# Will this change to a Trainium2 kernel pass its check?

The kernel runs 3 model parts in a row (qwen306, citri, f5) on the 8 cores of one Trainium2 chip. It is written with Tile and Bass and kept as a source tree under src/, which a build step joins into one file. The check builds it, runs it in the instruction-level simulator with the race detector on, and compares the outputs with a reference. The source before the change passes.

## The change

~~~diff
--- a/src/citri/config.py
+++ b/src/citri/config.py
@@ -8,6 +8,6 @@
 POSITIONS = 640
 EPS = 1e-6
 AHEAD = (3, 7)
-WARM = {"pool": (2, 4), "gate": (0, 6)}
+WARM = {"pool": (0, 2), "gate": (0, 6)}
 EDGE = 52
 
--- a/src/citri/gate.py
+++ b/src/citri/gate.py
@@ -27,15 +27,11 @@
         for i in range(CT):
             m = self.k.nc.tensor.matmul(self.acc, t["g16"][:, i : i + 1].to_broadcast([128, 128]), t[f"cy{i // 3}"][:, i % 3, :], start=False, stop=i == CT - 1)
         s.ends_at(s.pe(m), self.k.arena.psum[0], *(t[x] for x in ("cx0", "cx1", "cy0", "cy1", "g16", "dg1")), self.k.consts.ones)
-def gate(k, b, fill, during=None, behind=None):
+def gate(k, b, fill, behind=None):
     nc, t, c, ar = k.nc, k.t, k.consts, k.arena
     n = COLS[b]
     with Section(k, f"citri_gate{b}") as s:
-        if b:
-            during(s)
-            x, yb, rest = t["x1"][:, :, 2 : 2 + n], t["yb"][:, :, 0:n], t["cen"][:, :, 0:n]
-            ready = s.dve(nc.vector.tensor_tensor(out=rest, in0=yb, in1=x, op=ALU.add))
-        else:
+        if b == 0:
             last_column(k, s, 1)
             ahead = Ahead(k, s)
             s.sp.need(ahead.conv(0))
@@ -49,7 +45,10 @@
         z = ar.bank(4)[0:96, 16:17]
         s.dve.need(s.pe(chain(s, z, [(cols(w.t, i, 96), t["pool16"][:, i : i + 1]) for i in range(CT)])))
         m = s.dve(nc.vector.tensor_scalar(out=t["z16"][0:96, :], in0=z, scalar1=c.col(f"b_sq{b}")[0:96, :], scalar2=0.0, op0=ALU.add, op1=ALU.max))
-        if b == 0:
+        if b:
+            x, yb, rest = t["x1"][:, :, 2 : 2 + n], t["yb"][:, :, 0:n], t["cen"][:, :, 0:n]
+            ready = s.dve(nc.vector.tensor_tensor(out=rest, in0=yb, in1=x, op=ALU.add))
+        else:
             ahead.conv(1)
         s.pe.need(m)
         gate, at = ar.bank(4)[:, 24:30], c.where[f"b_ex{b}"][1]
--- a/src/f5/attention.py
+++ b/src/f5/attention.py
@@ -3,7 +3,7 @@
 from src.common.norm import rstd_diagonal, spread
 from src.common.order import Section
 from src.common.warm import warm
-from src.f5.setup import scale_weights
+from src.f5.setup import prepare, scale_weights
 from src.f5.config import EPS, KT, QT, SCALE, WARM, source
 ALU, ACT = mybir.AluOpType, mybir.ActivationFunctionType
 def centre(k):
@@ -14,17 +14,18 @@
 def norm(k, rows, fill):
     nc, f, ar = k.nc, k.f, k.arena
     with Section(k, "f5_norm") as s:
-        k.late.project(s, "up", 2, 4)
+        biases = prepare(k, s)
         sq = s.act(nc.scalar.activation(f["sq"][:, 0:6, :], f["hS"][:], ACT.Square))
         rest = rstd_diagonal(k, s, [f["sq"][:, i % 6, :] for i in range(KT)], [sq] * KT, 64, 1.0, EPS, 7, f["rs"], f["dg"])
         next(rest)
-        k.late.product(s, 2, 4)
-        take = rows(s)
+        biases()
+        k.late.project(s, "up", 2, 4)
         wide, m = spread(k, s, f["dg"], 64, 7, next(rest))
         s.act.need(m)
         m = s.act(nc.scalar.copy(f["rsS"][:], wide))
         s.ends_at(m, f["rsS"], f["sq"], ar.psum[3], f["hS"])
-        take()
+        k.late.product(s, 2, 4)
+        rows(s)()
         nc.scalar.preload_act_table(ACT.Exp)
         marks = [s.dve(nc.vector.tensor_scalar(out=f["xb"][:, i, :], in0=k.t["y1T"][:, source(i), 0:64], scalar1=f["mb"][:, i : i + 1], scalar2=None, op0=ALU.add)) for i in range(KT)]
         s.ends_at(marks[-1], f["xb"], f["mb"], k.t["y1T"])
--- a/src/f5/setup.py
+++ b/src/f5/setup.py
@@ -67,11 +67,14 @@
     for j in range(3):
         m = chain(s, acc[:, j : j + 1], [(cols(w[:, kk, :], j), f["sh16"][:, kk : kk + 1]) for kk in range(KT)])
     shifted = s.pe(m)
-    s.dve.need(derived(k, s), shifted)
-    for j, (n, scale) in enumerate((("q", 1.0), ("k", SCALE), ("v", 1.0))):
-        m = s.dve(nc.vector.tensor_scalar(out=f["bias"][:, j : j + 1], in0=acc[:, j : j + 1], scalar1=c.col(f"f5_b_{n}"), scalar2=scale, op0=ALU.add, op1=ALU.mult))
-    s.ends_at(m, f["bias"], k.arena.psum[1], c.cols[2])
+    derived(k, s)
     s.ends_at(shifted, f["sh16"], item.t)
+    def biases():
+        s.dve.need(shifted)
+        for j, (n, scale) in enumerate((("q", 1.0), ("k", SCALE), ("v", 1.0))):
+            m = s.dve(nc.vector.tensor_scalar(out=f["bias"][:, j : j + 1], in0=acc[:, j : j + 1], scalar1=c.col(f"f5_b_{n}"), scalar2=scale, op0=ALU.add, op1=ALU.mult))
+        s.ends_at(m, f["bias"], k.arena.psum[1], c.cols[2])
+    return biases
 def scale_weights(k, s):
     nc, f, m = k.nc, k.f, None
     item = k.stream.use(s, "fqkv")[0]
--- a/src/qwen306/late.py
+++ b/src/qwen306/late.py
@@ -37,11 +37,12 @@
     def product(self, s, g, bank):
         hid = self.k.q["hidL"]
         self.need(s, s.dve, ("up", g), ("silu", g))
-        m = s.dve(self.k.nc.vector.scalar_tensor_tensor(out=hid[:, 4 * g : 4 * g + 4, :].rearrange("p k n -> p (k n)"), in0=self.sil(g)[:], scalar=0.5, in1=self.four(bank), op0=ALU.mult, op1=ALU.mult))
+        m = self.mark(s, ("product", g), s.dve(self.k.nc.vector.scalar_tensor_tensor(out=hid[:, 4 * g : 4 * g + 4, :].rearrange("p k n -> p (k n)"), in0=self.sil(g)[:], scalar=0.5, in1=self.four(bank), op0=ALU.mult, op1=ALU.mult)))
         s.ends_at(m, hid, self.sil(g), self.k.arena.psum[bank // 2])
         return m
     def down(self, s, half, bank):
         k, hid = self.k, self.k.q["hidL"]
+        self.need(s, s.pe, ("product", 2))
         items = [k.stream.use(s, f"down{j}")[0].t for j in range(HT // 4)]
         for i in range(4):
             pairs = [(cols(blocks(items[kk // 4], 4)[:, kk % 4, :], 4 * half + i), hid[:, kk, :]) for kk in range(HT)]
--- a/src/schedule.py
+++ b/src/schedule.py
@@ -70,7 +70,7 @@
         block(k, 1)
         k.stream.fill("fwo1")
         sums(k, x)
-        gate(k, 1, None, lambda s: setup.prepare(k, s), lambda s, i, ready: setup.mean(k, s, i, ready))
+        gate(k, 1, None, lambda s, i, ready: setup.mean(k, s, i, ready))
         f5_attention.centre(k)
         x.gather_each(entry[0], sem=1)
         f5_attention.norm(k, lambda s: citri_output.own_rows(k, s), "fup3")
~~~

## Review

The change moves prepare from the gate section into f5_norm, splits the bias step off, and changes WARM and the late marks. This look opens src/f5/setup.py: what do prepare, mean and derived read, write and release?

~~~text
$ cat -n src/f5/setup.py | sed -n '1,80p'
1	from concourse import mybir
2	from src.common.mm import blocks, chain, cols, turn_blocks
3	from src.f5.config import GATE_A, GATE_M, KT, SCALE, SCALE_A, SCALE_M, SHIFT_A
4	ALU, ACT = mybir.AluOpType, mybir.ActivationFunctionType
5	def load(k, s):
6	    for j, n in enumerate(("f5_cos", "f5_sin")):
7	        m = s.dma(k.loads[2], k.f["cnat"][:, j], k.ins[n].rearrange("(i p) f -> p i f", p=128))
8	    s.ends_at(m, k.f["cnat"])
9	def tables(k, s):
10	    nc, f, ar = k.nc, k.f, k.arena
11	    a = s.pool(nc.gpsimd.memset(f["turn"][:], 0.0))
12	    b = s.pool(nc.gpsimd.memset(f["spread"][:], 0.0))
13	    s.pool.need(a, b)
14	    for odd, fill in ((1, 1.0), (0, -1.0)):
15	        half = f["turn"][:].rearrange("p (i e) -> p i e", e=2)[:, :, odd]
16	        turn = s.pool(nc.gpsimd.affine_select(out=half, in_=half, pattern=[[-2, 64]], compare_op=ALU.not_equal, fill=fill, base=odd - 1, channel_multiplier=1))
17	    wide = f["spread"][:].rearrange("p (h i e) -> p h i e", h=2, e=2)
18	    spread = s.pool(nc.gpsimd.affine_select(out=wide, in_=wide, pattern=[[0, 2], [-1, 32], [0, 2]], compare_op=ALU.not_equal, fill=1.0, base=0, channel_multiplier=1))
19	    s.dve.need(s.pe(turn_blocks(s, ar.bank16(7), [f["cnat"][:, j, i, :] for j in range(2) for i in range(4)])))
20	    m = s.dve(nc.vector.tensor_copy(f["c32"][:].rearrange("p j n -> p (j n)"), ar.bank16(7)[0:32, :]))
21	    for j, n in enumerate(("cosT", "sinT")):
22	        yield
23	        s.pe.need(m, spread)
24	        s.dve.need(s.pe(nc.tensor.matmul(ar.bank(7), f["spread"][:], f["c32"][:, j, :], start=True, stop=True)))
25	        m = s.dve(nc.vector.tensor_copy(f[n][:], ar.bank(7)))
26	    s.ends_at(turn, f["turn"])
27	    s.ends_at(m, f["spread"], f["cnat"], f["c32"], f["cosT"], f["sinT"], ar.psum[3])
28	def silu_cond(k, s):
29	    nc, f, cond = k.nc, k.f, k.consts.span("f5_cond")
30	    m = s.act(nc.scalar.activation(f["th"][:], cond, ACT.Tanh, scale=0.5))
31	    s.dve.need(m)
32	    m = s.dve(nc.vector.scalar_tensor_tensor(out=f["th"][:], in0=f["th"][:], scalar=1.0, in1=cond, op0=ALU.add, op1=ALU.mult))
33	    s.dve.need(m)
34	    m = s.dve(nc.vector.tensor_scalar(out=f["sc16"][:], in0=f["th"][:], scalar1=0.5, scalar2=None, op0=ALU.mult))
35	    s.ends_at(m, f["th"], f["sc16"], k.consts.cols[2])
36	    return m
37	def modulate(k, s, acc, ready):
38	    f = k.f
39	    s.pe.need(ready)
40	    w = [k.stream.use(s, f"fmod{j}") for j in range(2)]
41	    s.pe.need(*[loaded for _, loaded in w])
42	    for i in range(6):
43	        m = chain(s, acc[:, i : i + 1], [(cols(blocks(w[kk // 4][0].t, 4)[:, kk % 4, :], i), f["sc16"][:, kk : kk + 1]) for kk in range(KT)])
44	    last = s.pe(m)
45	    for j in range(2):
46	        k.stream.free(s, f"fmod{j}", last)
47	    s.ends_at(last, f["sc16"])
48	    return last
49	def keep(k, s, acc, done):
50	    s.dve.need(done)
51	    m = s.dve(k.nc.vector.tensor_tensor(out=k.f["modS"][:], in0=acc, in1=k.consts.span("f5_b_mod"), op=ALU.add))
52	    s.ends_at(m, k.f["modS"], k.consts.cols[2])
53	    return m
54	def derived(k, s):
55	    nc, f, c = k.nc, k.f, k.consts
56	    for j, (scale, gate, bias) in enumerate(((SCALE_A, GATE_A, "f5_b_o"), (SCALE_M, GATE_M, "f5_b_down"))):
57	        nc.vector.tensor_scalar(out=f["mod1"][:, 8 * j : 8 * j + 8], in0=f["mod"][:, 8 * scale : 8 * scale + 8], scalar1=1.0, scalar2=None, op0=ALU.add)
58	        m = s.dve(nc.vector.tensor_tensor(out=f["mb"][:, 8 * j : 8 * j + 8], in0=f["mod"][:, 8 * gate : 8 * gate + 8], in1=c.span(bias), op=ALU.mult))
59	    s.ends_at(m, f["mod"], f["mod1"], f["mb"], c.cols[2])
60	    return m
61	def prepare(k, s):
62	    nc, f, c = k.nc, k.f, k.consts
63	    item, loaded = k.stream.use(s, "fqkv")
64	    w, acc = blocks(item.t, KT), k.arena.bank(3)
65	    sh = s.dve(nc.vector.tensor_copy(f["sh16"][:], f["mod"][:, 8 * SHIFT_A : 8 * SHIFT_A + 8]))
66	    s.pe.need(loaded, sh)
67	    for j in range(3):
68	        m = chain(s, acc[:, j : j + 1], [(cols(w[:, kk, :], j), f["sh16"][:, kk : kk + 1]) for kk in range(KT)])
69	    shifted = s.pe(m)
70	    s.dve.need(derived(k, s), shifted)
71	    for j, (n, scale) in enumerate((("q", 1.0), ("k", SCALE), ("v", 1.0))):
72	        m = s.dve(nc.vector.tensor_scalar(out=f["bias"][:, j : j + 1], in0=acc[:, j : j + 1], scalar1=c.col(f"f5_b_{n}"), scalar2=scale, op0=ALU.add, op1=ALU.mult))
73	    s.ends_at(m, f["bias"], k.arena.psum[1], c.cols[2])
74	    s.ends_at(shifted, f["sh16"], item.t)
75	def scale_weights(k, s):
76	    nc, f, m = k.nc, k.f, None
77	    item = k.stream.use(s, "fqkv")[0]
78	    w, gain = blocks(item.t, KT), lambda i: f["mod1"][:, i : i + 1]
79	    for i in range(6):
80	        if i < 2:
~~~

Lines 61-74 of src/f5/setup.py: prepare uses stream item fqkv, writes sh16, reads mod, accumulates in bank 3, releases psum[1], sh16 and item.t; derived (54-60) reads mod and writes mod1 and mb. Mean was not in lines 1-80. This look: who reads mb, mod1 and bias in src/f5/attention.py, and which banks follow?

~~~text
$ cat -n src/f5/attention.py | sed -n '1,75p'
1	from concourse import mybir
2	from src.common.mm import blocks, chain, cols, turn_blocks
3	from src.common.norm import rstd_diagonal, spread
4	from src.common.order import Section
5	from src.common.warm import warm
6	from src.f5.setup import scale_weights
7	from src.f5.config import EPS, KT, QT, SCALE, WARM, source
8	ALU, ACT = mybir.AluOpType, mybir.ActivationFunctionType
9	def centre(k):
10	    nc, f, ar = k.nc, k.f, k.arena
11	    with Section(k, "f5_centre") as s:
12	        m = s.dve(nc.vector.scalar_tensor_tensor(out=f["hS"][:], in0=ar.bank(2)[:, 0:64].unsqueeze(1).to_broadcast([128, 6, 64]), scalar=-1.0, in1=k.t["y1T"][:, :, 0:64], op0=ALU.mult, op1=ALU.add))
13	        s.ends_at(m, f["hS"], ar.psum[1], k.t["y1T"])
14	def norm(k, rows, fill):
15	    nc, f, ar = k.nc, k.f, k.arena
16	    with Section(k, "f5_norm") as s:
17	        k.late.project(s, "up", 2, 4)
18	        sq = s.act(nc.scalar.activation(f["sq"][:, 0:6, :], f["hS"][:], ACT.Square))
19	        rest = rstd_diagonal(k, s, [f["sq"][:, i % 6, :] for i in range(KT)], [sq] * KT, 64, 1.0, EPS, 7, f["rs"], f["dg"])
20	        next(rest)
21	        k.late.product(s, 2, 4)
22	        take = rows(s)
23	        wide, m = spread(k, s, f["dg"], 64, 7, next(rest))
24	        s.act.need(m)
25	        m = s.act(nc.scalar.copy(f["rsS"][:], wide))
26	        s.ends_at(m, f["rsS"], f["sq"], ar.psum[3], f["hS"])
27	        take()
28	        nc.scalar.preload_act_table(ACT.Exp)
29	        marks = [s.dve(nc.vector.tensor_scalar(out=f["xb"][:, i, :], in0=k.t["y1T"][:, source(i), 0:64], scalar1=f["mb"][:, i : i + 1], scalar2=None, op0=ALU.add)) for i in range(KT)]
30	        s.ends_at(marks[-1], f["xb"], f["mb"], k.t["y1T"])
31	        s.ends_at(s.dve(nc.vector.memset(f["V"][:], 1.0)), f["V"])
32	        scale_weights(k, s)
33	        for half, bank in ((0, 5), (1, 3)):
34	            k.late.down(s, half, bank)
35	            if half:
36	                s.sp.need(k.late.marks["down", 1][1])
37	                k.stream.pump(s, fill)
38	            k.late.take(s, half, bank)
39	def qkv(k):
40	    with Section(k, "f5_qkv") as s:
41	        project_qkv(k, s)
42	def project_qkv(k, s):
43	    nc, f, c, ar = k.nc, k.f, k.consts, k.arena
44	    item, loaded = k.stream.use(s, "fqkv")
45	    s.pe.need(loaded)
46	    rstd = f["rsA"][:].rearrange("p r t -> p (r t)")
47	    biased, out = [], []
48	    def project(j, k0=0, k1=6):
49	        return chain(s, ar.bank(j), [(cols(blocks(item.t, KT)[:, kk, :], j), f["hA"][:, :, kk, :]) for kk in range(k0, k1)], first=not k0, more=k1 < 6)
50	    def bias(j, m, scale):
51	        s.dve.need(m)
52	        n = s.dve(nc.vector.tensor_tensor(out=f["qn"][:, j, :], in0=ar.bank(j), in1=rstd, op=ALU.mult))
53	        s.act.need(n)
54	        biased.append(s.act(nc.scalar.activation(f["qb"][:, j, :], f["qn"][:, j, :], ACT.Identity, bias=f["bias"][:, j : j + 1], scale=scale)))
55	        return n
56	    def turn(j):
57	        s.pe.need(biased[j])
58	        return s.pe(nc.tensor.matmul(ar.bank(3 + j), f["turn"][:], f["qb"][:, j, :], start=True, stop=True))
59	    def rope(j, turned):
60	        s.dve.need(biased[j])
61	        a = s.dve(nc.vector.tensor_tensor(out=f["t1"][:, j, :], in0=f["qb"][:, j, :], in1=f["cosT"][:], op=ALU.mult))
62	        s.dve.need(turned)
63	        b = s.dve(nc.vector.tensor_tensor(out=f["t2"][:, j, :], in0=ar.bank(3 + j), in1=f["sinT"][:], op=ALU.mult))
64	        s.dve.need(a, b)
65	        out.append(s.dve(nc.vector.tensor_tensor(out=f["qkT"][:, j, :], in0=f["t1"][:, j, :], in1=f["t2"][:, j, :], op=ALU.add)))
66	    ready = [s.pe(project(j)) for j in range(2)]
67	    s.sp.need(ready[0])
68	    k.stream.pump(s, "fdown1")
69	    for j, scale in enumerate((1.0, SCALE)):
70	        bias(j, ready[j], scale)
71	    project(2, 0, 3)
72	    turned = [turn(0)]
73	    ready.append(s.pe(project(2, 3, 6)))
74	    turned.append(turn(1))
75	    k.stream.free(s, "fqkv", ready[2])
~~~

The first eighty lines of src/f5/setup.py gave prepare and derived but not mean or the rest of scale_weights. This look: how do scale_weights and mean use item fqkv, mod1 and which waits stand in them?

~~~text
$ cat -n src/f5/setup.py | sed -n '75,130p'
75	def scale_weights(k, s):
76	    nc, f, m = k.nc, k.f, None
77	    item = k.stream.use(s, "fqkv")[0]
78	    w, gain = blocks(item.t, KT), lambda i: f["mod1"][:, i : i + 1]
79	    for i in range(6):
80	        if i < 2:
81	            s.dve.need(m)
82	            m = s.dve(nc.vector.tensor_scalar(out=f["wt"][:], in0=w[:, i + 6, :], scalar1=gain(i + 6), scalar2=None, op0=ALU.mult))
83	            s.dve.need(m)
84	            m = s.dve(nc.vector.scalar_tensor_tensor(out=w[:, i, :], in0=w[:, i, :], scalar=gain(i), in1=f["wt"][:], op0=ALU.mult, op1=ALU.add))
85	        else:
86	            m = s.dve(nc.vector.tensor_scalar(out=w[:, i, :], in0=w[:, i, :], scalar1=gain(i), scalar2=None, op0=ALU.mult))
87	    s.ends_at(m, item.t, f["wt"], f["mod1"])
88	def mean(k, s, i, ready):
89	    s.pe.need(ready)
90	    for again in range(1 + (i < 2)):
91	        m = k.nc.tensor.matmul(k.arena.bank(2)[:, 0:64], k.consts.ones[:], k.t["y1T"][:, i, 0:64], start=i + again == 0, stop=i == 5)
92	    s.ends_at(s.pe(m), k.arena.psum[1], k.consts.ones)
~~~

scale_weights (75-87) rewrites item.t in place on DVE; f5_norm releases psum[3] after the rsS copy; mean writes bank 2 on PE. Open hazards: mb and mod1 read without the wait on derived; bank 3 reused by down; rows against the rsS read of bank 7; WARM fields. Line 4 of src/f5/attention.py imports Section from src/common/order.py, and what its need and ends_at do was not shown by the earlier lines. This look: does need emit a semaphore wait at the next instruction, and does same-engine order count without it?

~~~text
$ cat -n src/common/order.py | sed -n '1,80p'
1	from typing import NamedTuple
2	class Mark(NamedTuple):
3	    lane: object
4	    n: int
5	class Lane:
6	    def __init__(self, engine, sem):
7	        self.engine, self.sem, self.n, self.seen = engine, sem, 0, {}
8	    def __call__(self, inst):
9	        inst.then_inc(self.sem, 1)
10	        self.n += 1
11	        return Mark(self, self.n)
12	    def need(self, *marks):
13	        for m in marks:
14	            if m is not None and self.seen.get(m.lane, 0) < m.n:
15	                self.engine.wait_ge(m.lane.sem, m.n)
16	                self.seen[m.lane] = m.n
17	class Section:
18	    def __init__(self, kit, name):
19	        self.kit, self.name, nc = kit, name, kit.nc
20	        self.pe = Lane(nc.tensor, kit.sems["pe"])
21	        self.act = Lane(nc.scalar, kit.sems["act"])
22	        self.dve = Lane(nc.vector, kit.sems["dve"])
23	        self.pool = Lane(nc.gpsimd, kit.sems["pool"])
24	        self.sp = Lane(nc.sync, kit.sems["sp"])
25	        self.dmas, self.ends, self.done = {}, {}, {}
26	    def __enter__(self):
27	        self.guard = self.kit.tc.tile_critical(name=self.name, done=self.done)
28	        self.guard.__enter__()
29	        return self
30	    def dma(self, sem, out, in_, engine=None):
31	        lane = self.dmas.setdefault(id(sem), Lane(None, sem))
32	        (engine or self.kit.nc.sync).dma_start(out=out, in_=in_).then_inc(sem, 16)
33	        lane.n += 16
34	        return Mark(lane, lane.n)
35	    def ends_at(self, mark, *tensors):
36	        for t in tensors:
37	            self.ends[id(t)] = (t, mark)
38	    def __exit__(self, *exc):
39	        if exc[0] is None:
40	            for t, mark in self.ends.values():
41	                self.done.setdefault((mark.lane.sem, mark.n), []).append(t[:])
42	            for lane in (self.pe, self.act, self.dve, self.pool, self.sp, *self.dmas.values()):
43	                if lane.n:
44	                    self.done.setdefault((lane.sem, lane.n), [])
45	        return self.guard.__exit__(*exc)
~~~

Section is a tile_critical with hand-made waits (src/common/order.py 12-45). In-section order is by need; section borders are by done. Lines of src/f5/attention.py call k.late.project, product, down and take, and the change adds a product mark in src/qwen306/late.py. This look: on which marks do project, product, down and take wait, and which banks do they write?

~~~text
$ cat -n src/qwen306/late.py | sed -n '1,80p'
1	from concourse import mybir
2	from src.common.mm import blocks, chain, cols, turn_blocks
3	from src.common.order import Section
4	from src.qwen306.config import EARLY, HT, KT, LATE
5	ALU, ACT = mybir.AluOpType, mybir.ActivationFunctionType
6	N = 2 * LATE
7	class Late:
8	    def __init__(self, k):
9	        self.k, self.marks = k, {}
10	    def mark(self, s, key, mark):
11	        self.marks[key] = s, mark
12	        return mark
13	    def need(self, s, lane, *keys):
14	        lane.need(*(m for of, m in map(self.marks.get, keys) if of is s))
15	    def four(self, bank):
16	        return self.k.arena.bank(bank)[:, 0 : 4 * N]
17	    def sil(self, g):
18	        return self.k.q[f"silL{g % 2}"]
19	    def project(self, s, name, g, bank):
20	        k, h = self.k, self.k.q["h2L"]
21	        item, loaded = k.stream.use(s, f"{name}{g}")
22	        s.pe.need(loaded)
23	        for i in range(4):
24	            m = chain(s, cols(k.arena.bank(bank), i, N), [(cols(blocks(item.t, KT)[:, kk, :], i), h[:, :, kk, :]) for kk in range(KT)])
25	        m = self.mark(s, (name, g), s.pe(m))
26	        k.stream.free(s, f"{name}{g}", m)
27	        s.ends_at(m, h, k.arena.psum[bank // 2])
28	        return m
29	    def silu(self, s, g, bank):
30	        nc, sil = self.k.nc, self.sil(g)
31	        self.need(s, s.act, ("gate", g))
32	        m = s.act(nc.scalar.activation(sil[:], self.four(bank), ACT.Tanh, scale=0.5))
33	        s.dve.need(m)
34	        m = self.mark(s, ("silu", g), s.dve(nc.vector.scalar_tensor_tensor(out=sil[:], in0=sil[:], scalar=1.0, in1=self.four(bank), op0=ALU.add, op1=ALU.mult)))
35	        s.ends_at(m, sil, self.k.arena.psum[bank // 2])
36	        return m
37	    def product(self, s, g, bank):
38	        hid = self.k.q["hidL"]
39	        self.need(s, s.dve, ("up", g), ("silu", g))
40	        m = s.dve(self.k.nc.vector.scalar_tensor_tensor(out=hid[:, 4 * g : 4 * g + 4, :].rearrange("p k n -> p (k n)"), in0=self.sil(g)[:], scalar=0.5, in1=self.four(bank), op0=ALU.mult, op1=ALU.mult))
41	        s.ends_at(m, hid, self.sil(g), self.k.arena.psum[bank // 2])
42	        return m
43	    def down(self, s, half, bank):
44	        k, hid = self.k, self.k.q["hidL"]
45	        items = [k.stream.use(s, f"down{j}")[0].t for j in range(HT // 4)]
46	        for i in range(4):
47	            pairs = [(cols(blocks(items[kk // 4], 4)[:, kk % 4, :], 4 * half + i), hid[:, kk, :]) for kk in range(HT)]
48	            m = chain(s, cols(k.arena.bank(bank), i, N), pairs)
49	        m = self.mark(s, ("down", half), s.pe(m))
50	        for j in range(HT // 4):
51	            k.stream.free(s, f"down{j}", m)
52	        s.ends_at(m, hid)
53	    def take(self, s, half, bank):
54	        nc, q, four = self.k.nc, self.k.q, slice(4 * half, 4 * half + 4)
55	        acc = self.four(bank).rearrange("p (k n) -> p k n", k=4)
56	        self.need(s, s.act, ("down", half))
57	        m = s.act(nc.scalar.copy(q["partSL"][:, four, :], acc[:, :, LATE:N]))
58	        s.ends_at(m, q["partSL"])
59	        s.dve.need(m)
60	        m = s.dve(nc.vector.tensor_tensor(out=q["xL"][:, four, :], in0=acc[:, :, 0:LATE], in1=q["xL"][:, four, :], op=ALU.add))
61	        s.ends_at(m, q["xL"], self.k.arena.psum[bank // 2])
62	def rows(k, s, lo, hi, bank, ready=None):
63	    nc, q = k.nc, k.q
64	    s.pe.need(ready)
65	    wide = k.arena.bank16(bank)
66	    done = s.pe(turn_blocks(s, wide, [q["y0T"][:, kk, 0:hi] for kk in range(KT)]))
67	    s.ends_at(done, q["y0T"], k.consts.ident)
68	    def take():
69	        s.act.need(done)
70	        m = s.act(nc.scalar.copy(q["y0all"][lo:hi, 0], wide[lo:hi, :]))
71	        s.ends_at(m, q["y0all"], k.arena.psum[bank // 2])
72	        return m
73	    return take
74	def finish(k):
75	    nc, q = k.nc, k.q
76	    with Section(k, "qwen_late") as s:
77	        m = s.dve(nc.vector.tensor_tensor(out=q["y0T"][:, :, EARLY:128], in0=q["xL"][:], in1=q["partRL"][:], op=ALU.add))
78	        s.ends_at(m, q["xL"], q["partRL"])
79	        rows(k, s, 64, 128, 6, m)()
~~~

The change removes the during argument of gate in src/citri/gate.py and moves the cen addition behind z16. This look: what does the whole of gate read and write for b equal to 1, and where does the warm of pool and gate start?

~~~text
$ cat -n src/citri/gate.py | sed -n '1,80p'
1	from concourse import mybir
2	from src.citri.mix import conv, last_column, three
3	from src.common.mm import chain, cols
4	from src.common.order import Section
5	from src.common.warm import warm
6	from src.citri.config import AHEAD, COLS, CT, POSITIONS, WARM
7	ALU, ACT, AX = mybir.AluOpType, mybir.ActivationFunctionType, mybir.AxisListType
8	class Ahead:
9	    def __init__(self, k, s):
10	        self.k, self.s, self.acc, self.got = k, s, k.arena.bank(0)[:, 0 : COLS[1]], []
11	    def conv(self, g):
12	        k, s = self.k, self.s
13	        done = conv(k, s, 1, AHEAD[g], lambda i: k.t[f"y16{g}"][:, i % 3, :], g)
14	        s.act.need(done)
15	        self.got.append(s.act(k.nc.scalar.copy(k.t[f"cy{g}"][:], three(k.arena.bank(AHEAD[g]), COLS[1]))))
16	        s.ends_at(self.got[g], k.arena.psum[AHEAD[g] // 2])
17	        s.ends_at(done, k.t[f"y16{g}"])
18	        return done
19	    def mean(self):
20	        for name, first in (("cx", True), ("cy", False)):
21	            for i in range(CT):
22	                self.s.pe.need(None if first else self.got[i // 3])
23	                self.k.nc.tensor.matmul(self.acc, self.k.consts.ones[:], self.k.t[f"{name}{i // 3}"][:, i % 3, :], start=first and i == 0, stop=False)
24	    def gated(self, ready):
25	        s, t = self.s, self.k.t
26	        s.pe.need(ready)
27	        for i in range(CT):
28	            m = self.k.nc.tensor.matmul(self.acc, t["g16"][:, i : i + 1].to_broadcast([128, 128]), t[f"cy{i // 3}"][:, i % 3, :], start=False, stop=i == CT - 1)
29	        s.ends_at(s.pe(m), self.k.arena.psum[0], *(t[x] for x in ("cx0", "cx1", "cy0", "cy1", "g16", "dg1")), self.k.consts.ones)
30	def gate(k, b, fill, during=None, behind=None):
31	    nc, t, c, ar = k.nc, k.t, k.consts, k.arena
32	    n = COLS[b]
33	    with Section(k, f"citri_gate{b}") as s:
34	        if b:
35	            during(s)
36	            x, yb, rest = t["x1"][:, :, 2 : 2 + n], t["yb"][:, :, 0:n], t["cen"][:, :, 0:n]
37	            ready = s.dve(nc.vector.tensor_tensor(out=rest, in0=yb, in1=x, op=ALU.add))
38	        else:
39	            last_column(k, s, 1)
40	            ahead = Ahead(k, s)
41	            s.sp.need(ahead.conv(0))
42	            k.stream.pump(s, fill)
43	        warm(k, s, WARM["pool"][b], 6)
44	        total = m = s.dve(nc.vector.tensor_reduce(out=t["pool"][:], in_=t["parts"][:].rearrange("p r f -> p f r"), axis=AX.X, op=ALU.add))
45	        s.dve.need(m)
46	        m = s.dve(nc.vector.scalar_tensor_tensor(out=t["pool16"][:], in0=t["pool"][:], scalar=1.0 / POSITIONS, in1=c.span(f"b_down{b}"), op0=ALU.mult, op1=ALU.add))
47	        w, _ = k.stream.use(s, f"cse{b}")
48	        s.pe.need(m)
49	        z = ar.bank(4)[0:96, 16:17]
50	        s.dve.need(s.pe(chain(s, z, [(cols(w.t, i, 96), t["pool16"][:, i : i + 1]) for i in range(CT)])))
51	        m = s.dve(nc.vector.tensor_scalar(out=t["z16"][0:96, :], in0=z, scalar1=c.col(f"b_sq{b}")[0:96, :], scalar2=0.0, op0=ALU.add, op1=ALU.max))
52	        if b == 0:
53	            ahead.conv(1)
54	        s.pe.need(m)
55	        gate, at = ar.bank(4)[:, 24:30], c.where[f"b_ex{b}"][1]
56	        nc.tensor.matmul(gate, c.ident[:], c.cols16[:, at : at + CT], start=True, stop=False)
57	        for i in range(CT):
58	            m = nc.tensor.matmul(gate[:, i : i + 1], w.t[0:96, 576 + 128 * i : 704 + 128 * i], t["z16"][0:96, :], start=False, stop=i == CT - 1)
59	        last = s.pe(m)
60	        if b == 0:
61	            ahead.mean()
62	        warm(k, s, WARM["gate"][b], 6)
63	        s.act.need(last)
64	        ex = s.act(nc.scalar.activation(t["gate"][:], gate, ACT.Tanh, scale=0.5))
65	        s.dve.need(ex)
66	        if b:
67	            s.dve.need(ready)
68	            for i in range(CT):
69	                m = s.dve(nc.vector.scalar_tensor_tensor(out=t["y1T"][:, i, :], in0=yb[:, i, :], scalar=t["gate"][:, i : i + 1], in1=rest[:, i, :], op0=ALU.mult, op1=ALU.add))
70	                behind(s, i, m)
71	            s.ends_at(m, t["y1T"], t["x1"], t["yb"], t["cen"])
72	        else:
73	            m = s.dve(nc.vector.tensor_scalar(out=t["g1"][:], in0=t["gate"][:], scalar1=1.0, scalar2=None, op0=ALU.add))
74	            s.ends_at(m, t["g1"])
75	            s.act.need(ex)
76	            ahead.gated(s.act(nc.scalar.activation(t["g16"][:], t["gate"][:], ACT.Copy, scale=2.0**-10)))
77	        k.stream.free(s, f"cse{b}", last)
78	        s.ends_at(ex, ar.psum[2])
79	        s.ends_at(last, c.cols16, c.ident)
80	        s.ends_at(m, *(t[x] for x in ("pool", "pool16", "z16", "gate")), c.cols[1], c.cols[2])
~~~

Line 5 of src/f5/attention.py imports warm from src/common/warm.py; the meaning of the pair that WARM holds is not yet known. This look: which instructions does warm issue, into which memory, and what do the two numbers count?

~~~text
$ cat -n src/common/warm.py | sed -n '1,50p'
1	def warm(k, s, n, bank):
2	    if n:
3	        cols = k.arena.warm[:]
4	        for _ in range(n):
5	            m = k.nc.tensor.matmul(k.arena.bank(bank), cols[:, 0:128], cols, start=True, stop=True)
6	        s.ends_at(s.pe(m), k.arena.warm, k.arena.psum[bank // 2])
~~~

Line 3 of src/f5/attention.py imports rstd_diagonal and spread from src/common/norm.py. This look: in which order do they put DVE, PE and ACT work, in which half of bank 7, and with which waits between?

~~~text
$ cat -n src/common/norm.py | sed -n '1,60p'
1	from concourse import mybir
2	from src.common.warm import warm
3	ALU = mybir.AluOpType
4	def mean_over_width(k, s, acc, tiles, ready):
5	    for i, t in enumerate(tiles):
6	        s.pe.need(ready[i * len(ready) // len(tiles)] if ready else None)
7	        m = k.nc.tensor.matmul(acc, k.consts.ones[:], t, start=i == 0, stop=i == len(tiles) - 1)
8	    return s.pe(m)
9	def rstd_diagonal(k, s, squares, ready, n, back, eps, bank, rs, diag, idle=0, spare=None):
10	    nc, c = k.nc, k.consts
11	    sums = k.arena.bank(bank)[0 : squares[0].shape[1], 0:1]
12	    for i, t in enumerate(squares):
13	        s.pe.need(ready[i])
14	        m = nc.tensor.matmul(sums, t, c.ones[:, 0:1], start=i == 0, stop=i == len(squares) - 1)
15	    m = s.pe(m)
16	    s.ends_at(m, c.ones)
17	    s.dve.need(m)
18	    warm(k, s, idle, spare)
19	    m = s.dve(nc.vector.tensor_scalar(out=rs[0:n, :], in0=sums[0:n, :], scalar1=back, scalar2=eps, op0=ALU.mult, op1=ALU.add))
20	    s.pool.need(m)
21	    m = s.pool(nc.gpsimd.tensor_tensor(out=rs[0:n, :], in0=rs[0:n, :], in1=c.minus_half[0:n, :], op=ALU.pow))
22	    s.ends_at(m, c.minus_half)
23	    yield m
24	    s.dve.need(m)
25	    m = s.dve(nc.vector.tensor_scalar(out=diag[0:n, 0:n], in0=c.ident32[0:n, 0:n], scalar1=rs[0:n, :], scalar2=None, op0=ALU.mult))
26	    s.ends_at(m, rs, c.ident32)
27	    yield m
28	def spread(k, s, diag, n, bank, ready):
29	    wide = k.arena.bank(bank)[:, 0:n]
30	    s.pe.need(ready)
31	    m = s.pe(k.nc.tensor.matmul(wide, k.consts.ones32[0:n, :], diag[0:n, 0:n], start=True, stop=True))
32	    s.ends_at(m, diag, k.consts.ones32, k.arena.psum[bank // 2])
33	    return wide, m
34	def spread_rstd(k, s, squares, ready, n, back, eps, bank, rs, diag, idle=0, spare=None):
35	    _, m = rstd_diagonal(k, s, squares, ready, n, back, eps, bank, rs, diag, idle, spare)
36	    return spread(k, s, diag, n, bank, m)
~~~

The diff shows that src/schedule.py calls gate, centre, gather_each and norm in that order. This look: what stands before and after them, and which sections or collectives run between?

~~~text
$ cat -n src/schedule.py | sed -n '1,80p'
1	from src.citri import output as citri_output
2	from src.citri import halo
3	from src.citri import plan as cplan
4	from src.citri.gate import gate
5	from src.citri.mix import block, sums
6	from src.common.arena import KEEP
7	from src.common.exchange import exchange
8	from src.common.kit import DVE, POOL, SP
9	from src.f5 import attention as f5_attention
10	from src.f5 import mlp as f5_mlp
11	from src.f5 import output as f5_output
12	from src.f5 import plan as fplan
13	from src.f5 import setup
14	from src.f5.config import SENDS
15	from src.qwen306 import late
16	from src.qwen306 import mlp as qmlp
17	from src.qwen306 import output as qwen_output
18	from src.qwen306 import plan as qplan
19	from src.qwen306.attention import Woven
20	from src.qwen306.config import EARLY
21	from src.qwen306.oproj import own_x
22	from src.qwen306.start import start, vectors
23	def plans(k):
24	    plan = k.arena.plan
25	    k.q = plan(qplan.TABLE, "q") | plan(qplan.IN_RING, "q", 0)
26	    k.t = plan(cplan.TABLE, "c") | plan(cplan.IN_RING, "c", 0)
27	    k.f = plan(fplan.TABLE, "f") | plan(fplan.KEPT, "f", KEEP)
28	    blocks, (mod, rest) = cplan.loads(k.ins), fplan.loads(k.ins)
29	    k.stream.plan([*qplan.loads(k.ins), *blocks[0], *mod], long=qplan.FIRST)
30	    k.stream.plan(blocks[1], cplan.PLACES)
31	    k.stream.plan(rest, fplan.PLACES)
32	    k.late = late.Late(k)
33	def run(k):
34	    plans(k)
35	    qwen(k)
36	    citri(k)
37	    f5(k)
38	def qwen(k):
39	    q = k.q
40	    start(k)
41	    k.rank(POOL)
42	    k.stream.fill("down0")
43	    vectors(k)
44	    with exchange(k, q["mixRB"][:], q["mixRA"][:], sems=2) as x:
45	        Woven(k).run()
46	        k.stream.fill("cup02")
47	        own_x(k)
48	        for sem, half in enumerate("BA"):
49	            x.all_to_all([tuple(q[f"mix{side}{half}"][:].rearrange("p r h t -> p r (h t)") for side in "RS")], "R p S f -> S p R f", sem=sem)
50	    k.rank(DVE)
51	    k.rank(SP)
52	    qmlp.own_pass(k)
53	    with exchange(k, q["partR0"][:], q["partR1"][:], k.t["eA"][:], sems=3) as x:
54	        qmlp.partner_pass(k, x)
55	        qmlp.finish(k)
56	        k.stream.fill("cse1")
57	        halo.gather(k, x, 2)
58	def citri(k):
59	    t, f = k.t, k.f
60	    mod = (f["mod"][:].rearrange("p (r f) -> p r f", r=8), f["modS"][:], "R p f -> S p R f")
61	    with exchange(k, t["parts"][:], mod[0], sems=2) as x:
62	        block(k, 0)
63	        k.stream.fill("cup12")
64	        sums(k, x)
65	        x.all_gather(mod, sem=1)
66	    gate(k, 0, "fup0")
67	    k.stream.fill("fup1")
68	    entry = [(f["hA"][:].rearrange("p r k t -> p r (k t)"), f["hS"][:].rearrange("p k t -> p (k t)"), "R p f -> S p R f"), (f["rsA"][:], f["rsS"][:], "R p f -> S p R f")]
69	    with exchange(k, t["parts"][:], *(out for out, _, _ in entry), sems=3) as x:
70	        block(k, 1)
71	        k.stream.fill("fwo1")
72	        sums(k, x)
73	        gate(k, 1, None, lambda s: setup.prepare(k, s), lambda s, i, ready: setup.mean(k, s, i, ready))
74	        f5_attention.centre(k)
75	        x.gather_each(entry[0], sem=1)
76	        f5_attention.norm(k, lambda s: citri_output.own_rows(k, s), "fup3")
77	        x.gather_each(entry[1], sem=2, wait=True)
78	def f5(k):
79	    f, q, rows = k.f, k.q, (citri_output.rows(k), qwen_output.rows(k, 0, EARLY))
80	    with exchange(k, f["mA"][:], q["partRL"][:], *(out[:, 1:] for move in rows for out, _ in move), sems=4) as x:
~~~

Lines 72-77 of src/schedule.py run sums, gate, centre, gather_each, norm, gather_each. Line 76 passes citri_output.own_rows as rows, and f5_norm now calls it after the rsS copy. This look: which bank and which y tile do own_rows and its take write, and with which waits?

~~~text
$ cat -n src/citri/output.py | sed -n '1,27p'
1	from concourse import mybir
2	from src.common import kit
3	from src.citri.config import CT
4	from src.common.mm import turn_blocks
5	from src.qwen306 import late
6	from src.qwen306.config import EARLY
7	from src.qwen306.output import put
8	ACT = mybir.ActivationFunctionType
9	def own_rows(k, s):
10	    nc, t, c, ar = k.nc, k.t, k.consts, k.arena
11	    qwen = late.rows(k, s, 0, EARLY, 1)
12	    turned = s.pe(turn_blocks(s, ar.bank16(6), [t["y1T"][:, i, :] for i in range(CT)]))
13	    s.ends_at(turned, c.ident)
14	    def take():
15	        qwen()
16	        s.act.need(turned)
17	        m = s.act(nc.scalar.copy(t["y1all"][0:88, 0], ar.bank16(6)[0:88, 0:768]))
18	        s.ends_at(m, t["y1all"], ar.psum[3])
19	    return take
20	def rows(k):
21	    y = k.t["y1all"]
22	    return [(y[lo:hi], y[lo:hi, 0]) for lo, hi in ((0, 64), (72, 88))]
23	def store(k):
24	    nc, t, out = k.nc, k.t, k.outs[1]
25	    with k.tc.If(k.rank(kit.SP) == 0):
26	        for first, n, slot in ((0, 64, 0), (512, 16, 72)):
27	            put(nc, out[first : first + 8 * n, :].rearrange("(r t) d -> t r d", t=n), t["y1all"][slot : slot + n])
~~~

Old waits of scale_weights, down and bank 3 are covered on the lines read. What does the check return?

## Verdict

1. The change moves prepare into f5_norm, splits off biases, delays product and own_rows, moves the cen sum behind z16, and lowers the pool warms from 2 and 4 to 0 and 2.
2. mb and mod1: the old code waited on derived; the new one does not. norm.py 20 makes Pool wait for the rs mark, a later DVE increment than derived's; line 24 makes DVE wait for Pool before diag. The xb reads and scale_weights follow. Closed.
3. Scaling fqkv in place: DVE waits for the bank 7 sums (norm.py 17), which PE runs behind the shifted chain. Closed.
4. Heaviest risk: down half 1 overwrites bank 3 after biases read it, and down reads hidL[8:12]. Formerly product stood ahead of diag, so spread's wait covered hidL. Now down waits for product 2, marked in this section and behind biases on DVE. It covers both. Closed.
5. Bank 2 and bank 3 share psum[1], and centre ends it on DVE.
6. own_rows uses banks 1 and 6, not bank 7, and ACT ends psum[3] last. Closed.
7. gate: ready is still awaited before y1T; warm with 0 issues nothing.
8. Engine orders in norm show no cycle: PE sums, up, spread, turns, down; DVE rs, biases, diag, product.

Forecast: passes.

## The check

~~~text
tile_stack_qwen306_citri_f5.py: 34 modules, 2130 lines
Relative error of output 0 in the simulator: 3.196e-03
Relative error of output 1 in the simulator: 3.697e-03
Relative error of output 2 in the simulator: 4.524e-03
1 passed
~~~

## What the pass rests on

The check passed with relative errors from 3.196e-03 to 4.524e-03, so the forecast held. The pass does not show which wait carries it; by the lines read it is the wait on product 2 in Late.down, since spread no longer stands behind product. Does the check object when only that wait is taken out?

The PE wait on product 2 in Late.down orders the DVE write of hidL[8:12] before the down matmuls read it. The DVE bias reads of bank 3 stand ahead of diag, so the wait of spread covers them already. Formerly product preceded diag on DVE, so the wait of spread covered hidL. Now product follows diag, and the own_rows transposes and down contain no other PE wait on DVE. Without this line the detector should report hidL as a race between PE and DVE.

~~~diff
--- a/src/qwen306/late.py
+++ b/src/qwen306/late.py
@@ -42,7 +42,6 @@
         return m
     def down(self, s, half, bank):
         k, hid = self.k, self.k.q["hidL"]
-        self.need(s, s.pe, ("product", 2))
         items = [k.stream.use(s, f"down{j}")[0].t for j in range(HT // 4)]
         for i in range(4):
             pairs = [(cols(blocks(items[kk // 4], 4)[:, kk % 4, :], 4 * half + i), hid[:, kk, :]) for kk in range(HT)]
~~~

Data race: a RaceCondition between the DVE product in src/qwen306/late.py and a PE matmul of down in f5_norm on hidL; likely not a bad read, as product likely finishes before the matmuls in simulated time.

~~~text
tile_stack_qwen306_citri_f5.py: 34 modules, 2129 lines
E   concourse.bass_interp.WorkerRaceCondition: Worker process crashed during simulation: 1 (exit code 1), 2 (exit code 1), 3 (exit code 1), 4 (exit code 1), 5 (exit code 1), 6 (exit code 1), 7 (exit code 1), 8 (exit code 1)
E   Worker 1 raised bass_rust.RaceCondition: Single-core race (core 0)
E   READ(timed_kernel/q_hidL_165) without proper synchronization with prior op WRITE(timed_kernel/q_hidL_165) which is DVE instruction #358, but this READ is only synchronized with DVE instructions through #357.
E   Prior Instruction I-5957 : DVE TensorScalarPtr wait:S[lane_act]>=155 out=[dt.bfloat16@timed_kernel/q_hidL_165_set+768:[[1152, 128], [1, 384]]] in=[dt.float32@timed_kernel/q_silL0_166_set:[[384, 128], [1, 384]], 0.5, dt.float32@pair2_set:[[1024, 128], [1, 384]]] op0=AluOpType.mult reverse0=False op1=AluOpType.mult reverse1=False apply_transpose=False is_tensor_scalar_addr=False is_scalar_tensor_tensor=True is_tensor_tensor_scan=False negate_second_output=False  update:S[lane_dve]++1 layer=timed_kernel
E   Current Instruction I-6005 :  PE Matmult out=[dt.float32@pair2_set+512:[[1024, 128], [1, 96]]] in=[dt.bfloat16@timed_kernel/q_hidL_165_set+768:[[1152, 128], [1, 96]], dt.bfloat16@timed_kernel/w_down2_272_set:[[4096, 128], [1, 128]]] start_tensor_calc=False stop_tensor_calc=False tile_size=(128, 128) tile_position=(0, 0)  layer=timed_kernel
E   Prior WRITE AP: PhysicalAccessPattern(ap=[[1152, 128], [1, 384]], offset=768, dtype=dt.bfloat16, dynamic_ap_info=None, memref='timed_kernel/q_hidL_165', memsetref='timed_kernel/q_hidL_165_set', shape_register=None, bass_ap=None)
E   Current READ AP: PhysicalAccessPattern(ap=[[1152, 128], [1, 96]], offset=768, dtype=dt.bfloat16, dynamic_ap_info=None, memref='timed_kernel/q_hidL_165', memsetref='timed_kernel/q_hidL_165_set', shape_register=None, bass_ap=None)
E   Shadow view of prior WRITE:2342
E   Shadow view of current READ:2369
E   Prior Instruction Traceback:
E     File "test_sim_stack_qwen306_citri_f5.py", line 1161, in test_tile_stack_qwen306_citri_f5
E       _rtest()
E     File "test_sim_stack_qwen306_citri_f5.py", line 867, in test_tile_stack_qwen306_citri_f5
E       _ret = tile_stack_qwen306_citri_f5_kernel(tc, ins, outs)
E     File "src/main.py:12, in tile_stack_qwen306_citri_f5_kernel
E       schedule__run(common_kit__Kit(tc, ins, outs, stack))
E     File "src/schedule.py:36, in schedule__run
E       schedule__citri(k)
E     File "src/schedule.py:76, in schedule__citri
E       f5_attention__norm(k, lambda s: citri_output__own_rows(k, s), "fup3")
E     File "src/f5/attention.py:27, in f5_attention__norm
E       k.late.product(s, 2, 4)
E     File "src/qwen306/late.py:40, in product
E       m = self.mark(s, ("product", g), s.dve(self.k.nc.vector.scalar_tensor_tensor(out=hid[:, 4 * g : 4 * g + 4, :].rearrange("p k n -> p (k n)"), in0=self.sil(g)[:], scalar=0.5, in1=self.four(bank), op0=qwen306_late__ALU.mult, op1=qwen306_late__ALU.mult)))
E   Current Instruction Traceback:
E     File "test_sim_stack_qwen306_citri_f5.py", line 1161, in test_tile_stack_qwen306_citri_f5
E       _rtest()
E     File "test_sim_stack_qwen306_citri_f5.py", line 867, in test_tile_stack_qwen306_citri_f5
E       _ret = tile_stack_qwen306_citri_f5_kernel(tc, ins, outs)
E     File "src/main.py:12, in tile_stack_qwen306_citri_f5_kernel
E       schedule__run(common_kit__Kit(tc, ins, outs, stack))
E     File "src/schedule.py:36, in schedule__run
E       schedule__citri(k)
E     File "src/schedule.py:76, in schedule__citri
E       f5_attention__norm(k, lambda s: citri_output__own_rows(k, s), "fup3")
E     File "src/f5/attention.py:35, in f5_attention__norm
E       k.late.down(s, half, bank)
E     File "src/qwen306/late.py:48, in down
E       m = common_mm__chain(s, common_mm__cols(k.arena.bank(bank), i, qwen306_late__N), pairs)
E     File "src/common/mm.py:5, in common_mm__chain
E       m = s.kit.nc.tensor.matmul(acc, lhs, rhs, start=first and i == 0, stop=not more and i == len(pairs) - 1)
E   caused by RuntimeError: in instruction I-6005: OpDebugInfo(OpDebugInfoData { op_name: None, tensorizer_id: None, filename: Some("tile_stack_qwen306_citri_f5.py"), lineno: Some(230), bass_funcname: Some("common_mm__chain"), kernel_name: Some("test_tile_stack_qwen306_citri_f5:timed_kernel"), 
E   (The other workers' errors are in this exception's `raised`, and on stderr.)
1 failed
~~~

## Why

In src/f5/attention.py the change puts product of group 2 behind spread, so spread's PE wait on the DVE diag mark no longer covers product's write of hidL. The changed Late.down in src/qwen306/late.py has PE wait for the mark of product 2, and the kernel passed. With that line alone removed, the check reported a RaceCondition: a PE matmul of down read hidL, synchronized with DVE through #357, while product's write was #358. The runs do not isolate the orders for the bias reads of bank 3, for mb or for mod1. In these runs, down's read of hidL held where PE had waited for a DVE mark at or behind product, and raced where its wait reached only the DVE instruction before product.

Read before the verdict: src/f5/setup.py:1-80, src/f5/attention.py:1-75, src/f5/setup.py:75-130, src/common/order.py:1-80, src/qwen306/late.py:1-80, src/citri/gate.py:1-80, src/common/warm.py:1-50, src/common/norm.py:1-60, src/schedule.py:1-80, src/citri/output.py:1-27.
